# Will this change to a Trainium2 kernel pass its check?

The kernel runs 3 model parts in a row (ditxl, bertb, codegen350) on the 8 cores of one Trainium2 chip. It is written with Tile and Bass and kept as a source tree under src/, which a build step joins into one file. The check builds it, runs it in the instruction-level simulator with the race detector on, and compares the outputs with a reference. The source before the change passes.

## The change

~~~diff
--- a/src/bertb/layer.py
+++ b/src/bertb/layer.py
@@ -5,7 +5,7 @@
 from src.codegen350 import loads as codegen, prep
 from src.ditxl import mlp as ditxl
 AF = mybir.ActivationFunctionType
-SENDS = 18
+SENDS = 15
 PE = "S0 S1 S2 S3 T0 S4 T1 S5 T2 X0 T3 T4 T5 X1"
 DVE = "S0 S1 S2 T0 S3 T1 S4 T2 S5 T3 X0 T4 T5 X1"
 def run(c):
--- a/src/bertb/qkv.py
+++ b/src/bertb/qkv.py
@@ -14,9 +14,12 @@
     return c.a.dram("bv_dram", (8 * MY_T, HEADS * (E + 1)), BF)
 def pe(c):
     a, s, pe = c.a, c.s, c.pe
-    pe.wait_ge(s.f_dve, 2)
     x = a["dy"][0:MY_T, 0:D]
-    transposes(c.nc, a.bank16(0)[:, 0 : KT * MY_T], [x[:, 128 * k : 128 * k + 128] for k in range(KT)], a["id_b"]).then_inc(s.bq_pe, 1)
+    for half in (0, 1):
+        pe.wait_ge(s.f_dve, 2 + half)
+        ps = a.bank16(0)[:, 3 * MY_T * half : 3 * MY_T * half + 3 * MY_T]
+        last = transposes(c.nc, ps, [x[:, 128 * k : 128 * k + 128] for k in range(3 * half, 3 * half + 3)], a["id_b"])
+    last.then_inc(s.bq_pe, 1)
     xT = [a["bxT"][:, MY_T * k : MY_T * k + MY_T] for k in range(KT)]
     w = a["bw_qkv"]
     def turned(which, bank):
--- a/src/codegen350/layer.py
+++ b/src/codegen350/layer.py
@@ -2,7 +2,7 @@
 from src.codegen350 import attn, loads, mlp, qkv
 from src.common.blocks import preload
 AF = mybir.ActivationFunctionType
-SENDS = 20
+SENDS = 17
 def run(c):
     loads.rows(c)
     qkv.pool(c)
--- a/src/ditxl/layer.py
+++ b/src/ditxl/layer.py
@@ -5,7 +5,8 @@
 from src.bertb import loads as bertb
 from src.ditxl import attn, gates, ln1, loads, mlp, mod, proj, qkv
 AF = mybir.ActivationFunctionType
-SENDS = 13
+SENDS = 10
+MLP_PE, MLP_DVE = "D0 D1 U0 D2 U1 W U2", "D0 D1 U0 D2 U1 U2"
 ATTN_PE = "Q0 Q1 S0 S1 Q2 T0 S2 Q3 T1 S3 V0 V1 T2 S4 V2 V3 T3 S5 V4 V5 T4 S6 T5 S7 M X0 T6 S8 T7 S9 T8 S10 T9 S11 T10 T11 X1"
 ATTN_ACT = "Q0 E0 Q2 E1 E2 V0 V1 E3 V2 V3 E4 V4 V5 E5 E6 E7 E8 E9 E10 E11"
 ATTN_DVE = "Q1 S0 S1 T0 S2 Q3 T1 S3 T2 S4 T3 S5 T4 S6 T5 S7 M X0 T6 S8 T7 S9 T8 S10 N T9 S11 T10 T11 X1"
@@ -45,9 +46,7 @@
     gates.pe(c, (6, 7))
     proj.pe(c)
     mlp.up_pe(c)
-    mlp.down_pe(c)
-    warm(c, 20, c.a["dw_up"][:, 0, 0:512], bank=2)
-    mlp.sum_pe(c)
+    steps(c, MLP_PE, {"D": mlp.down_pe, "U": mlp.sum_pe, "W": lambda c: warm(c, 8, c.a["dw_up"][:, 0, 0:512], bank=4)})
 def act(c):
     mod.silu_act(c)
     for n in range(6):
@@ -58,7 +57,8 @@
     proj.act(c)
     preload(c, AF.Gelu_apprx_tanh)
     mlp.up_act(c)
-    mlp.down_act(c)
+    for i in range(3):
+        mlp.down_out(c, i, 1)
 def dve(c):
     mod.silu_dve(c)
     for n in range(2):
@@ -73,6 +73,5 @@
     table["N"] = lambda c: mod.total(c, 18, 54, "dmod_all2", c.s.rx_mod2)
     steps(c, ATTN_DVE, table)
     proj.dve(c)
-    mlp.down_dve(c)
-    mlp.sum_dve(c)
+    steps(c, MLP_DVE, {"D": lambda c, i: mlp.down_out(c, i, 0), "U": mlp.sum_dve})
 
--- a/src/ditxl/mlp.py
+++ b/src/ditxl/mlp.py
@@ -7,6 +7,8 @@
 from src.ditxl.loads import AT
 ALU, AF = mybir.AluOpType, mybir.ActivationFunctionType
 DOWN = (4, 5, 6, 7, 0, 1)
+SUM = (2, 3, 2)
+ORDER = (2, 0, 1)
 def at(n):
     return slice(CHUNK * n, CHUNK * n + CHUNK)
 def up_pe(c):
@@ -39,35 +41,29 @@
         out = c.a["dhidT"][0 : HT[m], m, :].rearrange("p (c r t) -> p r c t", c=6, r=8)[:, 4 * half : 4 * half + 4]
         bias = c.a["cols"][0 : HT[m], COL_UP + m : COL_UP + m + 1]
         c.act.activation(out, ps, AF.Gelu_apprx_tanh, bias=bias).then_inc(c.s.u_act, 1)
-def down_pe(c):
-    c.pe.wait_ge(*landed(c, AT["w_down"]))
-    c.pe.wait_ge(*landed(c, AT["w_down64"]))
-    c.pe.wait_ge(c.s.u_act, 10)
-    c.pe.wait_ge(c.s.d_pool, 2)
-    for q in range(18):
-        piece, n = divmod(q, 3)
+def down_pe(c, i):
+    if i == 0:
+        c.pe.wait_ge(*landed(c, AT["w_down"]))
+        c.pe.wait_ge(*landed(c, AT["w_down64"]))
+        c.pe.wait_ge(c.s.u_act, 10)
+        c.pe.wait_ge(c.s.d_pool, 2)
+    for q in range(6 * i, 6 * i + 6):
         if q >= 6:
-            c.pe.wait_ge(*((c.s.d_act, piece - 1) if n == 1 else (c.s.d_dve, 2 * piece - 3 + n // 2)))
+            c.pe.wait_ge(c.s.d_act if q % 2 else c.s.d_dve, q // 2 - 2)
         for m in range(5):
-            hid = c.a["dhidT"][:, m, 128 * piece : 128 * piece + 128]
-            last = c.pe.matmul(c.a.bank(DOWN[q % 6])[:, 0:CHUNK], hid, c.a["dw_down"][:, m, at(n)], start=m == 0, stop=m == 4)
+            hid = c.a["dhidT"][:, m, 128 * (q % 6) : 128 * (q % 6) + 128]
+            last = c.pe.matmul(c.a.bank(DOWN[q % 6])[:, 0:CHUNK], hid, c.a["dw_down"][:, m, at(ORDER[i])], start=m == 0, stop=m == 4)
         last.then_inc(c.s.d_pe, 1)
-def down_dve(c):
-    for q in range(18):
-        piece, n = divmod(q, 3)
-        if n != 1:
-            c.dve.wait_ge(c.s.d_pe, q + 1)
-            c.dve.tensor_copy(c.a["dsend"][:, piece, at(n)], c.a.bank(DOWN[q % 6])[:, 0:CHUNK]).then_inc(c.s.d_dve, 1)
-def down_act(c):
-    for piece in range(6):
-        q = 3 * piece + 1
-        c.act.wait_ge(c.s.d_pe, q + 1)
-        c.act.copy(c.a["dsend"][:, piece, at(1)], c.a.bank(DOWN[q % 6])[:, 0:CHUNK]).then_inc(c.s.d_act, 1)
+def down_out(c, i, odd):
+    for q in range(6 * i + odd, 6 * i + 6, 2):
+        (c.act if odd else c.dve).wait_ge(c.s.d_pe, q + 1)
+        out, ps = c.a["dsend"][:, q % 6, at(ORDER[i])], c.a.bank(DOWN[q % 6])[:, 0:CHUNK]
+        (c.act.copy if odd else c.dve.tensor_copy)(out, ps).then_inc(c.s.d_act if odd else c.s.d_dve, 1)
 def down_send(c):
-    for piece in range(6):
-        c.pool.wait_ge(c.s.d_dve, 2 * piece + 2)
-        c.pool.wait_ge(c.s.d_act, piece + 1)
-        exchange.send(c, c.a["drecv"][piece::6, :, :], c.a["dsend"][:, piece, :], c.s.rx_rs, rearrange="R (S p) f -> S p R f")
+    for i, rx in enumerate((c.s.rx_rs0, c.s.rx_rs1, c.s.rx_rs2)):
+        c.pool.wait_ge(c.s.d_dve, 3 * i + 3)
+        c.pool.wait_ge(c.s.d_act, 3 * i + 3)
+        exchange.send(c, c.a["drecv"][:, :, at(ORDER[i])], c.a["dsend"][:, :, at(ORDER[i])], rx, rearrange="R (S p) t f -> S (p t) R f")
 def pad(c):
     c.pool.drain()
     c.pool.memset(c.a["dw_down"][64:128, 4, :], 0.0).then_inc(c.s.d_pool, 1)
@@ -81,22 +77,22 @@
     c.pool.tensor_tensor(c.a["dgate2"][:], c.a["dgate5"][:], c.a["dbd"][:], ALU.mult)
     c.pool.drain()
     c.pool.tensor_tensor(c.a["dx1"][:], c.a["dx1"][:], c.a["dgate2"][:], ALU.add).then_inc(c.s.f_pool, 1)
-def sum_pe(c):
-    c.pe.wait_ge(c.s.d_dve, 12)
-    c.pe.wait_ge(c.s.d_act, 6)
-    c.pe.wait_ge(c.s.rx_rs, 6 * exchange.PER_SEND)
-    for n in range(3):
-        for r in range(8):
-            last = c.pe.matmul(c.a.bank(2 + n)[0:MY_T, 0:CHUNK], c.a["id_b"][0:MY_T, 0:MY_T], c.a["drecv"][:, r, at(n)], start=r == 0, stop=r == 7)
-        last.then_inc(c.s.f_pe, 1)
-def sum_dve(c):
-    c.dve.wait_ge(c.s.f_pool, 1)
-    for n in range(3):
-        c.dve.wait_ge(c.s.f_pe, n + 1)
-        c.dve.tensor_tensor(c.a["dtmp"][:], c.a.bank(2 + n)[0:MY_T, 0:CHUNK], c.a["dgate5"][:, at(n)], ALU.mult)
-        c.dve.drain()
-        c.dve.tensor_tensor(c.a["dy"][:, at(n)], c.a["dtmp"][:], c.a["dx1"][:, at(n)], ALU.add).then_inc(c.s.f_dve, 1)
-        c.dve.drain()
+def sum_pe(c, i):
+    if i == 2:
+        c.pe.wait_ge(c.s.f_dve, 1)
+    c.pe.wait_ge((c.s.rx_rs0, c.s.rx_rs1, c.s.rx_rs2)[i], exchange.PER_SEND)
+    for r in range(8):
+        last = c.pe.matmul(c.a.bank(SUM[i])[0:MY_T, 0:CHUNK], c.a["id_b"][0:MY_T, 0:MY_T], c.a["drecv"][:, r, at(ORDER[i])], start=r == 0, stop=r == 7)
+    last.then_inc(c.s.f_pe, 1)
+def sum_dve(c, i):
+    if i == 0:
+        c.dve.wait_ge(c.s.f_pool, 1)
+    c.dve.wait_ge(c.s.f_pe, i + 1)
+    cols = at(ORDER[i])
+    c.dve.tensor_tensor(c.a["dtmp"][:], c.a.bank(SUM[i])[0:MY_T, 0:CHUNK], c.a["dgate5"][:, cols], ALU.mult)
+    c.dve.drain()
+    c.dve.tensor_tensor(c.a["dy"][:, cols], c.a["dtmp"][:], c.a["dx1"][:, cols], ALU.add).then_inc(c.s.f_dve, 1)
+    c.dve.drain()
 def y_all(c):
     return c.a.dram("dy_dram", (T, D), BF)
 def y_send(c):
~~~

## Review

The diff places a warm on bank 4 between U1 and U2 of MLP_PE, splits the transposes of dy into halves and walks columns in ORDER. Starting from the names warm, transposes and steps in the diff: where are these helpers defined, and which sites call warm and steps?

~~~text
$ grep -rnE 'def (warm|transposes|steps|preload|bank|bank16)\b|warm\(|steps\(|(^|[^_])CHUNK =|MY_T =|^D =|D, .* =|KT =' src
src/ditxl/config.py:1:T, D, HEADS, E = 768, 1152, 16, 72
src/ditxl/config.py:4:KT = D // 128
src/ditxl/config.py:7:MY_T = T // 8
src/ditxl/config.py:11:CHUNK = 384
src/ditxl/config.py:25:COL_MOD, COL_UP, COL_Q, COL_K = 0, 54, 59, 61
src/ditxl/layer.py:43:    steps(c, ATTN_PE, {"Q": qkv.pair_pe, "V": qkv.value_pe, "S": attn.scores_pe, "T": attn.turn_pe, "M": mod.second_pe, "X": attn.mix_pe})
src/ditxl/layer.py:44:    warm(c, 8, c.a["dw_qkv"][:, 0, :, :].rearrange("p w e -> p (w e)"))
src/ditxl/layer.py:49:    warm(c, 20, c.a["dw_up"][:, 0, 0:512], bank=2)
src/ditxl/layer.py:56:    steps(c, ATTN_ACT, {"Q": qkv.pair_out, "V": qkv.value_out, "E": attn.exp_act})
src/ditxl/layer.py:74:    steps(c, ATTN_DVE, table)
src/ditxl/mlp.py:21:    warm(c, 20, c.a["dw_up"][:, 0, 0:512])
src/common/arena.py:41:    def bank(self, i, n=1):
src/common/arena.py:43:    def bank16(self, i, n=1):
src/common/order.py:2:def steps(c, order, table):
src/common/blocks.py:1:def transposes(nc, out, ins, identity):
src/common/blocks.py:19:def warm(c, n, rhs, bank=0):
src/common/blocks.py:22:def preload(c, func):
src/bertb/proj.py:30:    warm(c, 12, a["bw_up"][:, 0, 0:512], bank=2)
src/bertb/config.py:1:T, D, HEADS, E = 384, 768, 12, 64
src/bertb/config.py:4:KT = D // 128
src/bertb/config.py:5:MY_T = T // 8
src/bertb/config.py:6:CHUNK = 384
src/bertb/layer.py:25:    warm(c, 8, c.a["bw_qkv"][:, 0, 0, 0:512])
src/bertb/layer.py:26:    steps(c, PE, {"S": attn.scores_pe, "T": attn.turn_pe, "X": attn.mix_pe})
src/bertb/layer.py:32:    warm(c, 6, c.a["ck"][:, 0, :, :].rearrange("p h f -> p (h f)"), bank=6)
src/bertb/layer.py:40:    steps(c, DVE, {"S": attn.max_dve, "T": attn.turn_dve, "X": attn.mix_dve})
src/codegen350/config.py:1:B, D, HEADS, E = 96, 1024, 16, 64
src/codegen350/config.py:7:KT = D // 128
~~~

The result places warm at src/common/blocks.py:19 and transposes at line 1, and steps in src/common/order.py:2; CHUNK is 384 in src/ditxl/config.py:11. These lines of blocks.py: does warm write its bank with any wait of its own, and how wide is that write?

~~~text
$ cat -n src/common/blocks.py | sed -n '1,40p'
1	def transposes(nc, out, ins, identity):
2	    last = None
3	    at = 0
4	    for t in ins:
5	        k = t.shape[0]
6	        last = nc.tensor.transpose(out[: t.shape[-1], at : at + k], t, identity[:k, :k])
7	        at += k
8	    return last
9	def accumulate(nc, out, pairs):
10	    last = None
11	    for i, (lhsT, rhs) in enumerate(pairs):
12	        last = nc.tensor.matmul(out, lhsT, rhs, start=i == 0, stop=i == len(pairs) - 1)
13	    return last
14	def by_tiles(nc, outs, lhsT, rhs, n_k):
15	    for k in range(n_k):
16	        for m, out in enumerate(outs):
17	            last = nc.tensor.matmul(out, lhsT(m, k), rhs(m, k), start=k == 0 and m == 0, stop=k == n_k - 1, skip_group_check=True)
18	    return last
19	def warm(c, n, rhs, bank=0):
20	    for _ in range(n):
21	        c.pe.matmul(c.a.bank(bank)[:, 0 : rhs.shape[-1]], c.a["id_b"][:], rhs, start=True, stop=True)
22	def preload(c, func):
23	    c.act.activation(c.a["junk"][:], c.a["mhalf"][:], func)
~~~

warm issues plain start matmuls over bank 4 with no wait, so W and the DVE reader of q = 12 in bank DOWN[0] = 4 are a hazard. Others: f_pool in the DVE's U0 may wait behind down_send, rx_rs0 to rx_rs2 must exist, the dy halves follow ORDER, SENDS changed. From the diff's src/ditxl/layer.py: in which order does pool issue its calls?

~~~text
$ cat -n src/ditxl/layer.py | sed -n '1,80p'
1	from src.common import consts
2	from concourse import mybir
3	from src.common.blocks import preload, warm
4	from src.common.order import steps
5	from src.bertb import loads as bertb
6	from src.ditxl import attn, gates, ln1, loads, mlp, mod, proj, qkv
7	AF = mybir.ActivationFunctionType
8	SENDS = 13
9	ATTN_PE = "Q0 Q1 S0 S1 Q2 T0 S2 Q3 T1 S3 V0 V1 T2 S4 V2 V3 T3 S5 V4 V5 T4 S6 T5 S7 M X0 T6 S8 T7 S9 T8 S10 T9 S11 T10 T11 X1"
10	ATTN_ACT = "Q0 E0 Q2 E1 E2 V0 V1 E3 V2 V3 E4 V4 V5 E5 E6 E7 E8 E9 E10 E11"
11	ATTN_DVE = "Q1 S0 S1 T0 S2 Q3 T1 S3 T2 S4 T3 S5 T4 S6 T5 S7 M X0 T6 S8 T7 S9 T8 S10 N T9 S11 T10 T11 X1"
12	def run(c):
13	    loads.first(c)
14	    bertb.early(c)
15	    pool(c)
16	    pe(c)
17	    act(c)
18	    dve(c)
19	def pool(c):
20	    consts.make(c)
21	    qkv.ones(c)
22	    for n in range(2):
23	        ln1.tile_pool(c, n)
24	    mod.first_send(c)
25	    for n in range(2, 6):
26	        ln1.tile_pool(c, n)
27	    qkv.value_pool(c)
28	    mod.second_send(c)
29	    attn.mix_send(c, 0)
30	    gates.pool(c)
31	    attn.mix_send(c, 1)
32	    proj.pool_residual(c)
33	    mlp.pad(c)
34	    proj.pool_rstd(c)
35	    proj.send(c)
36	    mlp.residual(c)
37	    mlp.down_send(c)
38	    c.pool.wait_ge(c.s.tx, SENDS * c.pool.remote_dma_broadcast_local_sem_inc)
39	def pe(c):
40	    mod.first_pe(c)
41	    mod.pack_pe(c)
42	    ln1.columns_pe(c)
43	    steps(c, ATTN_PE, {"Q": qkv.pair_pe, "V": qkv.value_pe, "S": attn.scores_pe, "T": attn.turn_pe, "M": mod.second_pe, "X": attn.mix_pe})
44	    warm(c, 8, c.a["dw_qkv"][:, 0, :, :].rearrange("p w e -> p (w e)"))
45	    gates.pe(c, (6, 7))
46	    proj.pe(c)
47	    mlp.up_pe(c)
48	    mlp.down_pe(c)
49	    warm(c, 20, c.a["dw_up"][:, 0, 0:512], bank=2)
50	    mlp.sum_pe(c)
51	def act(c):
52	    mod.silu_act(c)
53	    for n in range(6):
54	        ln1.tile_act(c, n)
55	    ln1.columns_out(c, (2, 5, 8), True)
56	    steps(c, ATTN_ACT, {"Q": qkv.pair_out, "V": qkv.value_out, "E": attn.exp_act})
57	    gates.act(c, (6, 7))
58	    proj.act(c)
59	    preload(c, AF.Gelu_apprx_tanh)
60	    mlp.up_act(c)
61	    mlp.down_act(c)
62	def dve(c):
63	    mod.silu_dve(c)
64	    for n in range(2):
65	        ln1.tile_dve(c, n)
66	    mod.first_dve(c)
67	    mod.pack_dve(c)
68	    for n in range(2, 6):
69	        ln1.tile_dve(c, n)
70	    mod.total(c, 0, 18, "dmod_all", c.s.rx_mod)
71	    ln1.columns_out(c, (0, 1, 3, 4, 6, 7), False)
72	    table = {"Q": qkv.pair_out, "S": attn.max_dve, "T": attn.turn_dve, "M": mod.second_dve, "X": attn.mix_dve}
73	    table["N"] = lambda c: mod.total(c, 18, 54, "dmod_all2", c.s.rx_mod2)
74	    steps(c, ATTN_DVE, table)
75	    proj.dve(c)
76	    mlp.down_dve(c)
77	    mlp.sum_dve(c)
~~~

The same blocks.py lines leave open whether any other count reaches PE before W. From the semaphore names in the diff: who increments and who waits on d_dve, d_act, d_pe, f_dve, f_pe and f_pool, and where are the rx_rs semaphores and SENDS used?

~~~text
$ grep -rnE '\b(d_dve|d_act|d_pe|f_dve|f_pe|f_pool|d_pool|rx_rs[0-9]?|SENDS|PER_SEND)\b' src
src/ditxl/proj.py:19:    c.pe.wait_ge(s.rx_mix, 2 * exchange.PER_SEND)
src/ditxl/layer.py:8:SENDS = 13
src/ditxl/layer.py:38:    c.pool.wait_ge(c.s.tx, SENDS * c.pool.remote_dma_broadcast_local_sem_inc)
src/ditxl/mlp.py:23:        c.pe.wait_ge(rx, exchange.PER_SEND)
src/ditxl/mlp.py:46:    c.pe.wait_ge(c.s.d_pool, 2)
src/ditxl/mlp.py:50:            c.pe.wait_ge(*((c.s.d_act, piece - 1) if n == 1 else (c.s.d_dve, 2 * piece - 3 + n // 2)))
src/ditxl/mlp.py:54:        last.then_inc(c.s.d_pe, 1)
src/ditxl/mlp.py:59:            c.dve.wait_ge(c.s.d_pe, q + 1)
src/ditxl/mlp.py:60:            c.dve.tensor_copy(c.a["dsend"][:, piece, at(n)], c.a.bank(DOWN[q % 6])[:, 0:CHUNK]).then_inc(c.s.d_dve, 1)
src/ditxl/mlp.py:64:        c.act.wait_ge(c.s.d_pe, q + 1)
src/ditxl/mlp.py:65:        c.act.copy(c.a["dsend"][:, piece, at(1)], c.a.bank(DOWN[q % 6])[:, 0:CHUNK]).then_inc(c.s.d_act, 1)
src/ditxl/mlp.py:68:        c.pool.wait_ge(c.s.d_dve, 2 * piece + 2)
src/ditxl/mlp.py:69:        c.pool.wait_ge(c.s.d_act, piece + 1)
src/ditxl/mlp.py:70:        exchange.send(c, c.a["drecv"][piece::6, :, :], c.a["dsend"][:, piece, :], c.s.rx_rs, rearrange="R (S p) f -> S p R f")
src/ditxl/mlp.py:73:    c.pool.memset(c.a["dw_down"][64:128, 4, :], 0.0).then_inc(c.s.d_pool, 1)
src/ditxl/mlp.py:75:    c.pool.memset(c.a["dhidT"][64:128, 4, :], 0.0).then_inc(c.s.d_pool, 1)
src/ditxl/mlp.py:83:    c.pool.tensor_tensor(c.a["dx1"][:], c.a["dx1"][:], c.a["dgate2"][:], ALU.add).then_inc(c.s.f_pool, 1)
src/ditxl/mlp.py:85:    c.pe.wait_ge(c.s.d_dve, 12)
src/ditxl/mlp.py:86:    c.pe.wait_ge(c.s.d_act, 6)
src/ditxl/mlp.py:87:    c.pe.wait_ge(c.s.rx_rs, 6 * exchange.PER_SEND)
src/ditxl/mlp.py:91:        last.then_inc(c.s.f_pe, 1)
src/ditxl/mlp.py:93:    c.dve.wait_ge(c.s.f_pool, 1)
src/ditxl/mlp.py:95:        c.dve.wait_ge(c.s.f_pe, n + 1)
src/ditxl/mlp.py:98:        c.dve.tensor_tensor(c.a["dy"][:, at(n)], c.a["dtmp"][:], c.a["dx1"][:, at(n)], ALU.add).then_inc(c.s.f_dve, 1)
src/ditxl/mlp.py:103:    c.pool.wait_ge(c.s.f_dve, 3)
src/ditxl/mod.py:59:    v.wait_ge(rx, exchange.PER_SEND)
src/common/exchange.py:1:PER_SEND = 16
src/bertb/layer.py:8:SENDS = 18
src/bertb/layer.py:23:    c.pool.wait_ge(c.s.tx, SENDS * c.pool.remote_dma_broadcast_local_sem_inc)
src/bertb/mlp.py:64:    g.wait_ge(s.rx_x3, exchange.PER_SEND)
src/bertb/attn.py:10:        c.pe.wait_ge(c.s.rx_k, exchange.PER_SEND)
src/bertb/loads.py:1:from src.common.exchange import PER_SEND
src/bertb/loads.py:13:    c.sp.wait_ge(c.s.rx_mix, 2 * PER_SEND)
src/bertb/loads.py:17:    c.sp.wait_ge(c.s.rx_h2c, PER_SEND)
src/bertb/loads.py:24:    c.sp.wait_ge(c.s.rx_k, PER_SEND)
src/bertb/qkv.py:17:    pe.wait_ge(s.f_dve, 2)
src/bertb/qkv.py:59:    g.wait_ge(s.rx_k, exchange.PER_SEND)
src/codegen350/layer.py:5:SENDS = 20
src/codegen350/layer.py:12:    c.pool.wait_ge(c.s.tx, SENDS * c.pool.remote_dma_broadcast_local_sem_inc)
src/codegen350/mlp.py:44:    c.pe.wait_ge(c.s.rx_part, exchange.PER_SEND)
(45 lines in all)
~~~

layer.py:36-37 puts residual before down_send, and mlp.py:83 increments f_pool there, so the f_pool wait in the DVE's U0 needs no later send; the listed d_dve, d_act waits give PE no count after D2 before W. rx_rs0 to rx_rs2 are unseen yet. From exchange.send in the diff: does send pass on the four-axis pattern, and on which semaphore does arrival count?

~~~text
$ cat -n src/common/exchange.py | sed -n '1,60p'
1	PER_SEND = 16
2	PER_SHARED = 32
3	def send(c, out, src, rx, **how):
4	    return c.pool.remote_dma_broadcast_einops(out, src, rx, c.s.tx, **how)
5	def gather(c, out, src, rx):
6	    return send(c, out, src, rx, repeat="R p f -> S p R f")
7	def all_to_all(c, out, src, rx):
8	    return send(c, out, src, rx, rearrange="R p S f -> S p R f")
9	def gather_rows(c, out, src, rx):
10	    return send(c, out, src, rx, repeat="R p f -> S (R p) f")
~~~

The semaphore grep closed the f_pool cycle, but the results so far did not print where the names on c.s come from or how much of the tree they share. From c.s, a["dsend"] and a["drecv"] in the diff: how are semaphores made, where do dsend, drecv, dy and bxT lie, and what shapes have they?

~~~text
$ grep -rnE '"(dsend|drecv|dy|bxT|dtmp|id_b)"|rx_rs|alloc_semaphore|__getattr__|sem_clear|semaphore\(' src
src/ditxl/gates.py:22:            last = c.pe.matmul(ps[0:MY_T, 128 * i : 128 * i + 128], c.a["dg_rep"][:, 3 * f + i, :], c.a["id_b"][:], start=True, stop=True)
src/ditxl/proj.py:22:        transposes(c.nc, turned(c, 4 + i, ks), [mix[:, 128 * k : 128 * k + 128] for k in ks], a["id_b"]).then_inc(s.p_pe, 1)
src/ditxl/proj.py:69:        v.tensor_tensor(a["dtmp"][:], a.bank(1 + n)[0:MY_T, 0:CHUNK], a["dgate2"][:, at(n)], ALU.mult)
src/ditxl/proj.py:71:        v.tensor_tensor(a["dx1"][:, at(n)], a["dtmp"][:], a["dx1"][:, at(n)], ALU.add)
src/ditxl/mlp.py:60:            c.dve.tensor_copy(c.a["dsend"][:, piece, at(n)], c.a.bank(DOWN[q % 6])[:, 0:CHUNK]).then_inc(c.s.d_dve, 1)
src/ditxl/mlp.py:65:        c.act.copy(c.a["dsend"][:, piece, at(1)], c.a.bank(DOWN[q % 6])[:, 0:CHUNK]).then_inc(c.s.d_act, 1)
src/ditxl/mlp.py:70:        exchange.send(c, c.a["drecv"][piece::6, :, :], c.a["dsend"][:, piece, :], c.s.rx_rs, rearrange="R (S p) f -> S p R f")
src/ditxl/mlp.py:87:    c.pe.wait_ge(c.s.rx_rs, 6 * exchange.PER_SEND)
src/ditxl/mlp.py:90:            last = c.pe.matmul(c.a.bank(2 + n)[0:MY_T, 0:CHUNK], c.a["id_b"][0:MY_T, 0:MY_T], c.a["drecv"][:, r, at(n)], start=r == 0, stop=r == 7)
src/ditxl/mlp.py:96:        c.dve.tensor_tensor(c.a["dtmp"][:], c.a.bank(2 + n)[0:MY_T, 0:CHUNK], c.a["dgate5"][:, at(n)], ALU.mult)
src/ditxl/mlp.py:98:        c.dve.tensor_tensor(c.a["dy"][:, at(n)], c.a["dtmp"][:], c.a["dx1"][:, at(n)], ALU.add).then_inc(c.s.f_dve, 1)
src/ditxl/mlp.py:104:    exchange.gather_rows(c, y_all(c)[:, :], c.a["dy"][:], c.s.rx_y)
src/ditxl/attn.py:33:    transposes(c.nc, c.a.bank16(4 + n % 2)[:, 0:768], [p[:, 128 * s : 128 * s + 128] for s in range(6)], c.a["id_b"]).then_inc(c.s.t_pe, 1)
src/ditxl/plan.py:7:    "r4": [[("dw_o", (128, KT, D), BF)], [("drecv", (MY_T, 8, D), BF)]],
src/ditxl/plan.py:11:        [("dh2_all", (128, 8, KT * MY_T), BF), ("dhidT", (128, 5, T), BF), ("dsend", (128, 6, D), BF)],
src/ditxl/plan.py:16:        ("dy", (MY_T, D), BF),
src/ditxl/plan.py:24:        ("dtmp", (MY_T, CHUNK), F32),
src/ditxl/mod.py:40:    transposes(c.nc, c.a.bank16(1)[:, 0:152], [c.a["rows"][:], c.a["rows2"][:]], c.a["id_b"]).then_inc(c.s.m_pe, 1)
src/ditxl/ln1.py:36:            last = transposes(c.nc, ps, [c.a["dx"][:, first + i, 128 * k : 128 * k + 128] for i in range(3)], c.a["id_b"])
src/common/order.py:23:    def __getattr__(self, name):
src/common/order.py:24:        self.__dict__[name] = self.tc.alloc_semaphore(f"k_{name}", fresh=name.startswith("rx"))
src/common/consts.py:6:        ("id_b", (128, 128), BF), ("id_f", (128, 128), F32), ("perm", (128, 96), BF), ("ones_b", (128, 128), BF),
src/common/consts.py:19:    g.memset(a["id_b"][:], 1.0)
src/common/consts.py:21:    where(g, a["id_b"][:], [[-1, 128]], 0, 1).then_inc(c.s.const, 1)
src/common/blocks.py:21:        c.pe.matmul(c.a.bank(bank)[:, 0 : rhs.shape[-1]], c.a["id_b"][:], rhs, start=True, stop=True)
src/bertb/proj.py:24:        transposes(c.nc, a.bank16(5 + half)[:, 0:HALF], ins, a["id_b"]).then_inc(s.bp_pe, 1)
src/bertb/proj.py:32:    transposes(c.nc, a.bank16(1)[:, 0 : KT * MY_T], [a["bxn"][:, 128 * k : 128 * k + 128] for k in range(KT)], a["id_b"]).then_inc(s.bp_pe, 1)
src/bertb/mlp.py:37:    transposes(c.nc, c.a.bank16(0)[:, 0 : KT * MY_T], ins, c.a["id_b"]).then_inc(c.s.bd_pe, 1)
src/bertb/attn.py:29:    transposes(c.nc, c.a.bank16(1 + m % 2)[:, 0:384], [p[:, 128 * s : 128 * s + 128] for s in range(3)], c.a["id_b"]).then_inc(c.s.bt_pe, 1)
src/bertb/plan.py:16:        ("bxT", (128, KT * MY_T), BF), ("bqT", (128, KT, 64), BF), ("bkT", (128, KT * MY_T), BF), ("bv", (MY_T, HEADS, E + 1), BF),
src/bertb/qkv.py:18:    x = a["dy"][0:MY_T, 0:D]
src/bertb/qkv.py:19:    transposes(c.nc, a.bank16(0)[:, 0 : KT * MY_T], [x[:, 128 * k : 128 * k + 128] for k in range(KT)], a["id_b"]).then_inc(s.bq_pe, 1)
src/bertb/qkv.py:20:    xT = [a["bxT"][:, MY_T * k : MY_T * k + MY_T] for k in range(KT)]
src/bertb/qkv.py:38:    v.tensor_copy(a["bxT"][:], a.bank16(0)[:, 0 : KT * MY_T]).then_inc(s.bq_dve, 1)
src/bertb/qkv.py:66:    g.tensor_tensor(a["bx1"][:], a["dy"][0:MY_T, 0:D], a["bbo"][:], ALU.add).then_inc(s.b_pool, 1)
src/codegen350/mlp.py:47:        last = c.pe.matmul(ps, c.a["id_b"][0:B, 0:B], c.a["crecv"][:, r, :], start=r == 0, stop=r == 7)
src/codegen350/attn.py:70:        last = pe.transpose(back(c)[:, i, :], a["cp"][:, i].rearrange("p j b -> p (j b)"), a["id_b"][0:GROUPS, 0:GROUPS])
src/codegen350/prep.py:42:        transposes(c.nc, c.a.bank16(BANKS[n % 4]), ins, c.a["id_b"]).then_inc(c.s.ck_pe, 1)
~~~

exchange.py shows send passing one einops pattern to remote_dma_broadcast_einops, rx to count; order.py:24 makes any semaphore on first use. Plan entries r4 and dsend have overlays. From order.py:24 in those results: does the tree use raw semaphores with no automatic dependency tracking, and does steps add ordering?

~~~text
$ cat -n src/common/order.py | sed -n '1,40p'
1	from contextlib import contextmanager
2	def steps(c, order, table):
3	    for step in order.split():
4	        f = table[step[0]]
5	        f(c, int(step[1:])) if step[1:] else f(c)
6	@contextmanager
7	def section(c, name, late=()):
8	    done = {}
9	    c.a.used.clear()
10	    with c.tc.tile_critical(name=name, done=done):
11	        yield
12	        for n, engine in (("pe", c.pe), ("act", c.act), ("dve", c.dve), ("pool", c.pool)):
13	            engine.drain().then_inc(getattr(c.s, f"end_{name}_{n}"), 1)
14	        late = {n: (sem, count) for sem, count, n in late}
15	        used = [t[:] for n, t in c.a.used.items() if n not in late] + [c.a.psum[:]]
16	        for n in ("pe", "act", "dve", "pool"):
17	            done[getattr(c.s, f"end_{name}_{n}"), 1] = used
18	        for n, key in late.items():
19	            done[key] = [c.a.made[n][:]]
20	class Sems:
21	    def __init__(self, tc):
22	        self.__dict__["tc"] = tc
23	    def __getattr__(self, name):
24	        self.__dict__[name] = self.tc.alloc_semaphore(f"k_{name}", fresh=name.startswith("rx"))
25	        return self.__dict__[name]
26	class Ctx:
27	    def __init__(self, tc, arena, ins):
28	        self.tc, self.nc, self.a, self.x = tc, tc.nc, arena, ins
29	        self.pe, self.act, self.dve, self.pool, self.sp = tc.nc.tensor, tc.nc.scalar, tc.nc.vector, tc.nc.gpsimd, tc.nc.sync
30	        self.s = Sems(tc)
31	        self.ring = [getattr(self.s, f"load{i}") for i in range(24)]
~~~

arena.py:41 and 43 in the first result define bank and bank16. Does the arena place PSUM banks by fixed address with raw access patterns, leaving the DVE read of bank 4 and the PE write by W ordered by semaphores alone, and how wide is a bank?

~~~text
$ cat -n src/common/arena.py | sed -n '1,60p'
1	from concourse import mybir
2	BF, F32 = mybir.dt.bfloat16, mybir.dt.float32
3	SIZE = {BF: 2, F32: 4}
4	BANK = 512
5	FIRST = 16512
6	SIZES = {"const": 8192, "r1": 36864, "r2": 27648, "r3": 9216, "r4": 20736, "r5": 21888, "r6": 36864, "act": 30720, "kt": 20480}
7	REGIONS, _at = {}, FIRST
8	for _name, _bytes in SIZES.items():
9	    REGIONS[_name] = (_at, _bytes)
10	    _at += _bytes
11	class Arena:
12	    def __init__(self, nc, plans):
13	        self.nc, self.where, self.made, self.used = nc, {}, {}, {}
14	        for plan in plans:
15	            for region, tenants in plan.items():
16	                base, size = REGIONS[region]
17	                for tenant in tenants:
18	                    at = 0
19	                    for name, shape, dtype in tenant:
20	                        assert name not in self.where, name
21	                        self.where[name] = (base + at, shape, dtype)
22	                        n = SIZE[dtype]
23	                        for d in shape[1:]:
24	                            n *= d
25	                        at += -(-n // 32) * 32
26	                    assert at <= size, (region, [t[0] for t in tenant], at, size)
27	        slab = nc.alloc_sbuf_tensor("arena", [128, sum(SIZES.values()) // 2], BF)
28	        assert nc.sbuf_base <= FIRST + sum(SIZES.values()) + 32, (nc.sbuf_base, slab)
29	        self.psum = nc.alloc_psum_tensor("psum", [128, 8 * BANK], F32)
30	    def __getitem__(self, name):
31	        if name not in self.made:
32	            offset, shape, dtype = self.where[name]
33	            self.made[name] = self.nc.alloc_sbuf_tensor_at(name, list(shape), dtype, offset=offset)
34	        self.used[name] = self.made[name]
35	        return self.made[name]
36	    def dram(self, name, shape, dtype):
37	        if name not in self.made:
38	            self.made[name] = self.nc.dram_tensor(name, list(shape), dtype, addr_space="Shared")
39	        self.used[name] = self.made[name]
40	        return self.made[name]
41	    def bank(self, i, n=1):
42	        return self.psum[:, i * BANK : (i + n) * BANK]
43	    def bank16(self, i, n=1):
44	        return self.bank(i, n).bitcast(BF)
~~~

The diff alters the sum and the down loop, and the grep printed single lines of mlp.py only. From the diff's src/ditxl/mlp.py: which banks do up_pe and its readers use, and which waits order banks 2 and 3 before U0?

~~~text
$ cat -n src/ditxl/mlp.py | sed -n '1,60p'
1	from concourse import mybir
2	from src.common import exchange
3	from src.common.arena import BF
4	from src.common.blocks import warm
5	from src.common.stream import landed
6	from src.ditxl.config import CHUNK, COL_UP, D, HT, KT, MY_T, T
7	from src.ditxl.loads import AT
8	ALU, AF = mybir.AluOpType, mybir.ActivationFunctionType
9	DOWN = (4, 5, 6, 7, 0, 1)
10	def at(n):
11	    return slice(CHUNK * n, CHUNK * n + CHUNK)
12	def up_pe(c):
13	    h2 = c.a["dh2_all"][:].rearrange("p r (k t) -> p r k t", k=KT)
14	    def product(n, k):
15	        m, half = divmod(n, 2)
16	        w = c.a["dw_up"][:, k, 128 * m : 128 * m + HT[m]]
17	        return c.pe.matmul(c.a.bank(n % 8)[0 : HT[m], 0:CHUNK], w, h2[:, 4 * half : 4 * half + 4, k, :], start=k == 0, stop=k == KT - 1)
18	    c.pe.wait_ge(*landed(c, AT["w_up"]))
19	    c.pe.wait_ge(c.s.p_dve, 7)
20	    c.pe.wait_ge(c.s.p_act, 2)
21	    warm(c, 20, c.a["dw_up"][:, 0, 0:512])
22	    for piece, rx in enumerate((c.s.rx_h2a, c.s.rx_h2b, c.s.rx_h2c)):
23	        c.pe.wait_ge(rx, exchange.PER_SEND)
24	        if piece < 2:
25	            for k in range(3 * piece, 3 * piece + 3):
26	                for n in range(8):
27	                    product(n, k)
28	    for n in range(10):
29	        if n >= 8:
30	            c.pe.wait_ge(c.s.u_act, n - 7)
31	        for k in range(6 if n < 8 else 0, KT):
32	            last = product(n, k)
33	        last.then_inc(c.s.u_pe, 1)
34	def up_act(c):
35	    for n in range(10):
36	        m, half = divmod(n, 2)
37	        c.act.wait_ge(c.s.u_pe, n + 1)
38	        ps = c.a.bank(n % 8)[0 : HT[m], 0:CHUNK].rearrange("p (r c t) -> p r c t", r=4, c=6)
39	        out = c.a["dhidT"][0 : HT[m], m, :].rearrange("p (c r t) -> p r c t", c=6, r=8)[:, 4 * half : 4 * half + 4]
40	        bias = c.a["cols"][0 : HT[m], COL_UP + m : COL_UP + m + 1]
41	        c.act.activation(out, ps, AF.Gelu_apprx_tanh, bias=bias).then_inc(c.s.u_act, 1)
42	def down_pe(c):
43	    c.pe.wait_ge(*landed(c, AT["w_down"]))
44	    c.pe.wait_ge(*landed(c, AT["w_down64"]))
45	    c.pe.wait_ge(c.s.u_act, 10)
46	    c.pe.wait_ge(c.s.d_pool, 2)
47	    for q in range(18):
48	        piece, n = divmod(q, 3)
49	        if q >= 6:
50	            c.pe.wait_ge(*((c.s.d_act, piece - 1) if n == 1 else (c.s.d_dve, 2 * piece - 3 + n // 2)))
51	        for m in range(5):
52	            hid = c.a["dhidT"][:, m, 128 * piece : 128 * piece + 128]
53	            last = c.pe.matmul(c.a.bank(DOWN[q % 6])[:, 0:CHUNK], hid, c.a["dw_down"][:, m, at(n)], start=m == 0, stop=m == 4)
54	        last.then_inc(c.s.d_pe, 1)
55	def down_dve(c):
56	    for q in range(18):
57	        piece, n = divmod(q, 3)
58	        if n != 1:
59	            c.dve.wait_ge(c.s.d_pe, q + 1)
60	            c.dve.tensor_copy(c.a["dsend"][:, piece, at(n)], c.a.bank(DOWN[q % 6])[:, 0:CHUNK]).then_inc(c.s.d_dve, 1)
~~~

The listings so far show raw semaphores inside tile_critical, fixed banks of 512 F32, up_pe over banks 0 to 7 and its reader ACT counted by u_act 10. So nothing read orders W against q = 12. Open: the new send pattern and the fresh rx semaphores. From exchange.py:4 and order.py:24: where does the library define remote_dma_broadcast_einops and alloc_semaphore, and what limits do they state?

~~~text
$ grep -rnE 'def (remote_dma_broadcast_einops|alloc_semaphore|_parse_einops|einops_[a-z_]*)|\bfresh\b' lib/concourse
(library or docs, not printed)
~~~

The grep pointed to lib/concourse/bass.py:811 for the einops send and lib/concourse/tile_rust.pyi:734-749 for alloc_semaphore, where a fresh id comes from a limited supply. From that hit in bass.py: does the send accept a source with a partition group (S p) and a free axis t, moved to a destination whose rows are (p t)?

~~~text
$ cat -n lib/concourse/bass.py | sed -n '811,885p'
(library or docs, not printed)
~~~

bass.py:811-846 forwards the pattern to the Rust part, so these lines do not show whether the new four-axis pattern is accepted. The diff's W and its q = 12 reader remain unordered on the lines read. From the bank slices at arena.py:41-42: do the documents say how races on PSUM are found, and what rule an einops send must meet?

~~~text
$ grep -rnE 'race detector|[Rr]ace detect|happens.before|vector clock|broadcast_einops|PSUM.{0,60}\brac(e|y)\b' docs
(library or docs, not printed)
~~~

The last result did answer on PSUM: docs/trainium-docs/memories/02-psum.md:206 says that the race detector reports unordered accesses of two engines to one bank and quadrant. It printed no rule for the einops pattern, so that and the supply of fresh semaphores stay open. Does the check stop on the unordered pair of W and the q = 12 copy in bank 4?

## Verdict

1. The change sends down products in three column rounds, interleaves sums with them, and puts warm W on bank 4 between U1 and U2.
2. Before, warm used bank 2 (layer.py:49), outside DOWN = (4, 5, 6, 7, 0, 1) at mlp.py:9.
3. Now q = 12 fills DOWN[0] = bank 4, and DVE's D2 copies it out, raising d_dve to 7. warm (blocks.py:19-21) has no wait. Before W, PE waits at most for d_dve 6 (q = 16: 16 // 2 - 2) and d_act 6 (q = 17). U1 waits rx_rs1, whose send waits d_dve 6 and d_act 6. The f_dve 1 wait comes in U2, after W, and DVE raises it in U0, before D2. So the copy of q = 12 and W's write are unordered. order.py:24 and arena.py:41-42 give raw semaphores and banks; the PSUM page says such pairs are reported. This weighs most and likely fires.
4. Cycle through f_pool: closed, residual precedes down_send (layer.py:36-37, mlp.py:83).
5. Halves of dy: CHUNK = 384 and ORDER (2, 0, 1) finish columns 0 to 383 at f_dve 2 and 384 to 767 at 3; closed.
6. Bank 2 reuse: U2 waits f_dve 1, after the read in U0; closed.
7. SENDS falls by 6 - 3 = 3, as the diff has it in all three layers. Einops acceptance, fresh semaphore supply and overlays of dw_up and drecv stay open, weighed lower.

Forecast: data race.

## The check

~~~text
tile_stack_ditxl_bertb_codegen350.py: 37 modules, 1623 lines
E   concourse.bass_interp.WorkerRaceCondition: Worker process crashed during simulation: 3 (exit code 1), 4 (exit code 1), 6 (exit code 1), 7 (exit code 1), 8 (exit code 1)
E   Worker 3 raised bass_rust.PsumBankConflict: PSUM bank conflict (core 2): PE WRITE(psum) and the earlier DVE READ(psum) both use PSUM bank 4, partitions 0-31, and nothing orders them: the earlier instruction is DVE instruction #117 and engine PE is only synchronized with DVE instructions through #114. Two engines may not access one 2048-byte PSUM bank within the same 32-partition quadrant at the same time, reads included and whether or not their bytes overlap (here partitions 0-127 on DVE and 0-127 on PE): the bank is one single-ported RAM per partition and the hardware does not arbitrate. On trn2 the NEFF runs to completion and NRT reports TRAINIUM_NC_ERROR_TYPE_PSUM_COLLISION (NRT_EXEC_COMPLETED_WITH_ERR, code 1004), a colliding read can return corrupted data and a colliding Activation or DVE write is mostly dropped; measured for every pairing of a PE write, an Activation read or write and a DVE read or write in one block, clean across quadrants and across banks. Order the two with a semaphore wait, or put them on different banks. (neuron-cc's scheduler fences such pairs, in a p
E   Prior Instruction I-1616 : DVE TensorCopy wait:S[k_d_pe]>=13 out=[dt.bfloat16@timed_kernel/dsend_333_set+384:[[6912, 128], [1, 384]]] in=[dt.float32@psum_set+2048:[[4096, 128], [1, 384]]]  update:S[k_d_dve]++1 layer=timed_kernel
E   Current Instruction I-1248 :  PE Matmult out=[dt.float32@psum_set+2048:[[4096, 128], [1, 512]]] in=[dt.bfloat16@timed_kernel/dw_up_155_set:[[5184, 128], [1, 512]], dt.bfloat16@timed_kernel/id_b_183_set:[[128, 128], [1, 128]]] start_tensor_calc=True stop_tensor_calc=True tile_size=(128, 128) tile_position=(0, 0)  layer=timed_kernel
E   Prior READ AP: PhysicalAccessPattern(ap=[[4096, 128], [1, 384]], offset=2048, dtype=dt.float32, dynamic_ap_info=None, memref='psum', memsetref='psum_set', shape_register=None, bass_ap=None)
E   Current WRITE AP: PhysicalAccessPattern(ap=[[4096, 128], [1, 512]], offset=2048, dtype=dt.float32, dynamic_ap_info=None, memref='psum', memsetref='psum_set', shape_register=None, bass_ap=None)
E   Prior Instruction Traceback:
E     File "test_sim_stack_ditxl_bertb_codegen350.py", line 1161, in test_tile_stack_ditxl_bertb_codegen350
E       _rtest()
E     File "test_sim_stack_ditxl_bertb_codegen350.py", line 867, in test_tile_stack_ditxl_bertb_codegen350
E       _ret = tile_stack_ditxl_bertb_codegen350_kernel(tc, ins, outs)
E     File "src/main.py:7, in tile_stack_ditxl_bertb_codegen350_kernel
E       schedule__program(tc, ins, outs)
E     File "src/schedule.py:16, in schedule__program
E       ditxl_layer__run(c)
E     File "src/ditxl/layer.py:19, in ditxl_layer__run
E       ditxl_layer__dve(c)
E     File "src/ditxl/layer.py:76, in ditxl_layer__dve
E       common_order__steps(c, ditxl_layer__MLP_DVE, {"D": lambda c, i: ditxl_mlp__down_out(c, i, 0), "U": ditxl_mlp__sum_dve})
E     File "src/common/order.py:5, in common_order__steps
E       f(c, int(step[1:])) if step[1:] else f(c)
E     File "src/ditxl/layer.py:76, in <lambda>
E       common_order__steps(c, ditxl_layer__MLP_DVE, {"D": lambda c, i: ditxl_mlp__down_out(c, i, 0), "U": ditxl_mlp__sum_dve})
E     File "src/ditxl/mlp.py:61, in ditxl_mlp__down_out
E       (c.act.copy if odd else c.dve.tensor_copy)(out, ps).then_inc(c.s.d_act if odd else c.s.d_dve, 1)
E   Current Instruction Traceback:
E     File "test_sim_stack_ditxl_bertb_codegen350.py", line 1161, in test_tile_stack_ditxl_bertb_codegen350
E       _rtest()
E     File "test_sim_stack_ditxl_bertb_codegen350.py", line 867, in test_tile_stack_ditxl_bertb_codegen350
E       _ret = tile_stack_ditxl_bertb_codegen350_kernel(tc, ins, outs)
E     File "src/main.py:7, in tile_stack_ditxl_bertb_codegen350_kernel
E       schedule__program(tc, ins, outs)
E     File "src/schedule.py:16, in schedule__program
E       ditxl_layer__run(c)
E     File "src/ditxl/layer.py:17, in ditxl_layer__run
E       ditxl_layer__pe(c)
E     File "src/ditxl/layer.py:49, in ditxl_layer__pe
E       common_order__steps(c, ditxl_layer__MLP_PE, {"D": ditxl_mlp__down_pe, "U": ditxl_mlp__sum_pe, "W": lambda c: common_blocks__warm(c, 8, c.a["dw_up"][:, 0, 0:512], bank=4)})
E     File "src/common/order.py:5, in common_order__steps
E       f(c, int(step[1:])) if step[1:] else f(c)
...
E       common_order__steps(c, ditxl_layer__MLP_PE, {"D": ditxl_mlp__down_pe, "U": ditxl_mlp__sum_pe, "W": lambda c: common_blocks__warm(c, 8, c.a["dw_up"][:, 0, 0:512], bank=4)})
E     File "src/common/blocks.py:21, in common_blocks__warm
E       c.pe.matmul(c.a.bank(bank)[:, 0 : rhs.shape[-1]], c.a["id_b"][:], rhs, start=True, stop=True)
E   (The other workers' errors are in this exception's `raised`, and on stderr.)
1 failed
~~~

## Finding the cause

The run showed that PE's W at layer.py:49 wrote bank 4 while PE had only synchronised with DVE through #114, and that the q = 12 copy is #117. From the printed list of crashed workers and the message's name: does check.log hold any other kind of error than this bank 4 pair?

~~~text
$ grep -rnE 'raised|Conflict|RaceCondition|SemaphoreRace' check.log
349:E   concourse.bass_interp.WorkerRaceCondition: Worker process crashed during simulation: 3 (exit code 1), 4 (exit code 1), 6 (exit code 1), 7 (exit code 1), 8 (exit code 1)
350:E   Worker 3 raised bass_rust.PsumBankConflict: PSUM bank conflict (core 2): PE WRITE(psum) and the earlier DVE READ(psum) both use PSUM bank 4, partitions 0-31, and nothing orders them: the earlier instruction is DVE instruction #117 and engine PE is only synchronized with DVE instructions through #114. Two engine
398:E   (The other workers' errors are in this exception's `raised`, and on stderr.)
~~~

The matched lines show no other kind: line 350 names the bank 4 pair, raised by worker 3 on core 2. W also reads dw_up, and sends use dsend and drecv. From the plan.py lines printed by the earlier grep: which tensors share bytes with dw_up, dsend and drecv?

~~~text
$ cat -n src/ditxl/plan.py | sed -n '1,40p'
1	from src.common.arena import BF, F32
2	from src.ditxl.config import CHUNK, D, E, HID, KT, MY_E, MY_T, T
3	PLAN = {
4	    "r1": [[("dw_mod", (128, 6 * D), BF), ("dw_mod16", (16, 6 * D), BF)]],
5	    "r2": [[("dx", (128, 6, D), BF), ("dhT", (128, KT, T), BF)]],
6	    "r3": [[("dw_qkv", (128, KT, 3, MY_E), BF)]],
7	    "r4": [[("dw_o", (128, KT, D), BF)], [("drecv", (MY_T, 8, D), BF)]],
8	    "r5": [[("dw_up", (128, KT, HID), BF), ("dw_down", (128, 5, D), BF)]],
9	    "r6": [
10	        [("dqk", (72, 2, 2, T), BF), ("dv", (128, 6, 2, E + 1), BF), ("dpT", (128, 2, 6, T), BF), ("dp", (128, 4, T), BF)],
11	        [("dh2_all", (128, 8, KT * MY_T), BF), ("dhidT", (128, 5, T), BF), ("dsend", (128, 6, D), BF)],
12	    ],
13	    "kt": [[("dg_rep", (128, 18, MY_T), BF), ("dgap", (128, 576), BF),
14	            ("dgate2", (MY_T, D), F32), ("dgate5", (MY_T, D), F32), ("dx1", (MY_T, D), F32)]],
15	    "act": [[
16	        ("dy", (MY_T, D), BF),
17	        ("dcond", (128, 2), BF), ("dtanh", (128, 2), F32), ("dsilu", (128, 2), BF),
18	        ("dmod_part", (128, 54), F32), ("dmod_all", (128, 8, 18), F32), ("dmod_all2", (128, 8, 36), F32), ("dmod", (128, 54), F32),
19	        ("dst", (128, 6, 18), F32), ("dmv", (128, 6, 2), F32), ("drstd", (128, 6), F32), ("dnb", (128, 6), F32), ("dbq", (72, 2), F32),
20	        ("dnmax", (128, 12), F32), ("drinv", (MY_T, 16), F32), ("dbv", (128, MY_E), BF),
21	        ("dx_own", (MY_T, D), BF), ("dbo", (MY_T, D), BF), ("dbd", (MY_T, D), BF),
22	        ("dxn2", (MY_T, D), BF), ("dmix", (MY_T, 8, MY_E), BF), ("dmix_all", (MY_T, 8, MY_E), BF),
23	        ("dmixT", (128, KT * MY_T), BF), ("dh2T", (128, KT * MY_T), BF),
24	        ("dtmp", (MY_T, CHUNK), F32),
25	    ]],
26	}
~~~

Plan lines 7-11 put dw_up in r5 beside dw_down, drecv over dw_o in r4, and dsend behind dhidT in r6. Which tenants of the next model lie in r4, r5 and r6? The file is src/bertb/plan.py, printed by the earlier grep for bxT.

~~~text
$ cat -n src/bertb/plan.py | sed -n '1,40p'
1	from src.common.arena import BF, F32
2	from src.bertb.config import D, E, HEADS, HM, KT, MY_T
3	VECTORS = ("bbv", "bbo", "bga", "bba", "bbd", "bgm", "bbm")
4	PLAN = {
5	    "r1": [[("bw_up", (128, KT, HM * 128), BF)]],
6	    "r2": [[("bw_qkv", (128, 3, KT, D), BF)]],
7	    "r3": [[("bw_o", (128, KT, D), BF)]],
8	    "r4": [[("bxT3_all", (128, 8, KT * MY_T), BF)]],
9	    "r6": [[("bw_down", (128, HM, D), BF)]],
10	    "kt": [[
11	        ("bkT_all", (128, 8, KT * MY_T), BF), ("bv_all", (128, 3, HEADS, E + 1), BF),
12	        ("bp", (128, 6, 384), BF), ("bpT", (128, 6, 384), BF), ("bmix", (MY_T, D), BF),
13	    ]],
14	    "act": [[
15	        ("dy_stays", (128, 1152), BF),
16	        ("bxT", (128, KT * MY_T), BF), ("bqT", (128, KT, 64), BF), ("bkT", (128, KT * MY_T), BF), ("bv", (MY_T, HEADS, E + 1), BF),
17	        ("bnmax", (128, 6), F32), ("brinv", (MY_T, HEADS), F32), ("bmixT", (128, KT * MY_T), BF),
18	        ("bx1", (MY_T, D), F32), ("bt", (MY_T, D), F32), ("bxn", (MY_T, D), BF), ("bx1T", (128, KT * MY_T), BF), ("bhidT", (128, HM * MY_T), BF),
19	        ("bst", (MY_T, 24), F32), ("bmv", (MY_T, 2), F32), ("brstd", (MY_T, 1), F32),
20	        *((n, (MY_T, D), BF) for n in VECTORS),
21	        ("by", (MY_T, D), BF), ("bxT3", (128, KT * MY_T), BF),
22	    ]],
23	}
~~~

bertb's plan puts bw_down in r6 over dh2_all, dhidT and dsend, bxT3_all in r4 over drecv, and bkT_all and bv_all in kt; it has no r5. From the semaphore grep's hits in src/bertb/loads.py: behind which waits are these loads issued?

~~~text
$ cat -n src/bertb/loads.py | sed -n '1,50p'
1	from src.common.exchange import PER_SEND
2	from src.common.stream import issue
3	from src.bertb.config import MY_T
4	from src.bertb.plan import VECTORS
5	from src.ditxl.loads import LOADS as BEFORE
6	NAMES = ["q", "k", "v", "o", "up", *VECTORS, "down"]
7	AT = {n: BEFORE + i for i, n in enumerate(NAMES)}
8	LOADS = BEFORE + len(NAMES)
9	KEYS = dict(zip(VECTORS, ("b_v", "b_o", "g_a", "b_a", "b_down", "g_m", "b_m")))
10	def early(c):
11	    w = {n: c.x[f"bertb_w_{n}"][:, :].rearrange("(k p) c -> p k c", p=128) for n in ("q", "k", "v", "o", "up")}
12	    c.sp.wait_ge(c.s.q_pe, 10)
13	    c.sp.wait_ge(c.s.rx_mix, 2 * PER_SEND)
14	    for i, n in enumerate("qkv"):
15	        issue(c, AT[n], c.a["bw_qkv"][:, i, :, :], w[n])
16	    c.sp.wait_ge(c.s.m_pe, 3)
17	    c.sp.wait_ge(c.s.rx_h2c, PER_SEND)
18	    issue(c, AT["o"], c.a["bw_o"][:], w["o"])
19	    issue(c, AT["up"], c.a["bw_up"][:], w["up"])
20	def vectors(c):
21	    for n in VECTORS:
22	        issue(c, AT[n], c.a[n][:], c.x[f"bertb_{KEYS[n]}"][:].partition_broadcast(MY_T))
23	def late(c):
24	    c.sp.wait_ge(c.s.rx_k, PER_SEND)
25	    issue(c, AT["down"], c.a["bw_down"][:], c.x["bertb_w_down"][:, :].rearrange("(k p) c -> p k c", p=128))
~~~

bertb/loads.py:24-25 issues bw_down behind rx_k, which needs every core's key send, so that load stays after the sums. r5 with dw_up has no bertb tenant. From the codegen350 imports in the diff's context lines: which codegen tenant takes r5, and what do its loads wait for?

~~~text
$ grep -rnE '"r5"|"r4"|wait_ge|issue\(|def ' src/codegen350/loads.py
9:def cache(c, name, out, past):
12:        issue(c, AT[f"{name}{j}"], out[32 * j : 32 * j + 32].rearrange("p i h f -> p (i h) f"), src)
13:def run(c):
15:    c.sp.wait_ge(s.bp_pe, 3)
17:        issue(c, AT[n], a[f"c{n}"][:], x[f"codegen350_{n}"][0, :].partition_broadcast(128))
19:        issue(c, AT[f"w{n}"], a["cw"][:, i, :, :], x[f"codegen350_w_{n}"][:, :].rearrange("(k p) c -> p k c", p=128))
21:    issue(c, AT["up"], a["cw_up"][:], x["codegen350_w_up"][:, :].rearrange("(k p) c -> p k c", p=128))
22:    issue(c, AT["down"], a["cw_down"][:], x["codegen350_w_down"][:, :].rearrange("(k p) c -> p k c", p=128))
23:    issue(c, AT["bd"], a["cbd"][:], x["codegen350_b_down"][:].partition_broadcast(B))
24:    c.sp.wait_ge(s.bd_pe, 1)
25:    c.sp.wait_ge(s.rx_x3, PER_SEND)
27:        issue(c, AT[f"o{i}"], a["cw_o"][64 * i : 64 * i + 64, :, :], x["codegen350_w_o"][:, :].rearrange("(h e) c -> e h c", h=2))
29:def rows(c):
30:    c.sp.wait_ge(c.s.rx_y1, PER_SHARED)
~~~

codegen350/loads.py:15 puts its weight loads behind bp_pe 3; the r5 pattern matched no line in that file, so the later tenant of dw_up was not shown and stays open. The callers of cache at line 9 were not shown either. Does one wait for d_dve 7 ahead of W cure the bank 4 pair and let the check go on to the outputs?

PsumBankConflict names bank 4: PE's matmul from blocks.py:21, reached from the W step at layer.py:49, and the DVE tensor_copy at mlp.py:61 that waits for d_pe 13, so q = 12. The change gives q = 12 bank DOWN[0] = 4 and places W with bank=4 between U1 and U2. Before W, PE waits for d_dve up to 6 (q = 16: 16 // 2 - 2) and for rx_rs1, whose send waits for d_dve 6. The copy of q = 12 is the seventh even q (0, 2, 4, 6, 8, 10, 12) and raises d_dve to 7, so nothing orders W behind it. Waiting for 7 cannot close a cycle: ahead of the copy, DVE needs f_pool 1, which precedes down_send, and f_pe 1 from U0, which PE issues before W.

~~~diff
--- a/src/ditxl/layer.py
+++ b/src/ditxl/layer.py
@@ -46,7 +46,7 @@
     gates.pe(c, (6, 7))
     proj.pe(c)
     mlp.up_pe(c)
-    steps(c, MLP_PE, {"D": mlp.down_pe, "U": mlp.sum_pe, "W": lambda c: warm(c, 8, c.a["dw_up"][:, 0, 0:512], bank=4)})
+    steps(c, MLP_PE, {"D": mlp.down_pe, "U": mlp.sum_pe, "W": mlp.warm_pe})
 def act(c):
     mod.silu_act(c)
     for n in range(6):
--- a/src/ditxl/mlp.py
+++ b/src/ditxl/mlp.py
@@ -77,6 +77,9 @@
     c.pool.tensor_tensor(c.a["dgate2"][:], c.a["dgate5"][:], c.a["dbd"][:], ALU.mult)
     c.pool.drain()
     c.pool.tensor_tensor(c.a["dx1"][:], c.a["dx1"][:], c.a["dgate2"][:], ALU.add).then_inc(c.s.f_pool, 1)
+def warm_pe(c):
+    c.pe.wait_ge(c.s.d_dve, 7)
+    warm(c, 8, c.a["dw_up"][:, 0, 0:512], bank=4)
 def sum_pe(c, i):
     if i == 2:
         c.pe.wait_ge(c.s.f_dve, 1)
~~~

The bank 4 conflict between W and the copy of q = 12 should disappear, because PE then waits for the seventh DVE copy. The check likely passes on all 8 cores; the later tenant of the bytes of dw_up is the remaining doubt.

~~~text
tile_stack_ditxl_bertb_codegen350.py: 37 modules, 1626 lines
Relative error of output 0 in the simulator: 2.482e-03
Relative error of output 1 in the simulator: 4.501e-03
Relative error of output 2 in the simulator: 6.042e-03
1 passed
~~~

The fix was run again with one part left out at a time (lines of the changed kernel):
- src/ditxl/layer.py:49: needed; without it: E   concourse.bass_interp.WorkerRaceCondition: Worker process crashed during simulation: 2 (exit code 1), 3 (exit code 1), 4 (exit code 1), 5 (exit code 1), 7 (exit code 1), 8 (exit code 1)
- src/ditxl/mlp.py:80: needed; without it: 

## Why

The changed kernel fails in PSUM bank 4. In D2, q = 12 fills DOWN[0], which is bank 4, and the DVE copy in down_out (src/ditxl/mlp.py) raises d_dve to 7. The W step at src/ditxl/layer.py:49 writes that bank through warm, which has no wait; before it PE waits for d_dve only up to 6, and the send behind rx_rs1 also waits for 6. The check raised PsumBankConflict on this pair. With a wait for d_dve 7 ahead of W, still on bank 4, it passed.

Here the warm between the down products and the last sum failed where PE's waits stopped one copy short of the last earlier reader of its bank, and held where they covered that reader: u_act 10 for bank 2 before the change, d_dve 7 for bank 4 in the fix.

Read before the verdict: src/common/blocks.py:1-40, src/ditxl/layer.py:1-80, src/common/exchange.py:1-60, src/common/order.py:1-40, src/common/arena.py:1-60, src/ditxl/mlp.py:1-60, lib/concourse/bass.py:811-885.
